# Will this change to a Trainium2 kernel pass its check?

The kernel runs 3 model parts in a row (gpt2xl, stablelm, starcoder3) on the 8 cores of one Trainium2 chip. It is written with Tile and Bass and kept as a source tree under src/, which a build step joins into one file. The check builds it, runs it in the instruction-level simulator with the race detector on, and compares the outputs with a reference. The source before the change passes.

## The change

~~~diff
--- a/src/common/consts.py
+++ b/src/common/consts.py
@@ -36,5 +36,7 @@
     nc.gpsimd.memset(stage, 1.0)
     nc.gpsimd.affine_select(stage, stage, [[-16, 8], [-1, 16]], ALU.is_equal, 0.0, base=0, channel_multiplier=1)
     nc.vector.memset(m.pick, 0.0)
-    nc.vector.tensor_reduce(m.pick[:, 32:48], stage.rearrange("p r a -> p a r"), mybir.AxisListType.X, ALU.max)
+    nc.vector.tensor_reduce(m.pick[:, 48:64], stage.rearrange("p r a -> p a r"), mybir.AxisListType.X, ALU.max)
+def rows_of(m, first, n):
+    return m.pick[:, 48 - first:48 - first + n]
 
--- a/src/common/norm.py
+++ b/src/common/norm.py
@@ -16,10 +16,10 @@
     s.last(m.dve, st, mv)
     return mark
 def scales(m, s, mv, eps, mark):
-    g, n = m.nc.gpsimd, mv.shape[0]
+    g, lo, n = m.nc.gpsimd, mv.start_partition(), mv.shape[0]
     m.pool.wait(mark)
     m.pool.wait(m.pool.tick(g.tensor_scalar(mv[:, 1:2], mv[:, 1:2], eps, None, ALU.add)))
-    m.pool.wait(m.pool.tick(g.tensor_tensor(mv[:, 2:3], mv[:, 1:2], m.minus_half[0:n, :], ALU.pow)))
+    m.pool.wait(m.pool.tick(g.tensor_tensor(mv[:, 2:3], mv[:, 1:2], m.minus_half[lo:lo + n, :], ALU.pow)))
     mark = m.pool.tick(g.tensor_scalar(mv[:, 3:4], mv[:, 0:1], mv[:, 2:3], -1.0, ALU.mult, ALU.mult))
     s.last(m.pool, mv, m.minus_half)
     return mark
--- a/src/common/tables.py
+++ b/src/common/tables.py
@@ -7,12 +7,12 @@
     m.ones = p("ones", "K", 768, [128, 128])
     m.cols1 = p("cols1", "K", 1024, [128, 64], F32)
     m.cols2 = p("cols2", "K", 1280, [128, 80], F32)
-    m.pick = p("pick", "K", 1600, [128, 80])
+    m.pick = p("pick", "K", 4032, [128, 112])
     m.minus_half = p("minus_half", "K", 1792, [128, 1], F32)
     m.warm = p("warm", "K", 2304, [128, 1], F32)
-    m.stage2 = p("stage2", "K", 4032, [80, 128])
+    m.stage2 = p("stage2", "H", 768, [80, 128])
     m.silu_free = [(), ()]
-    m.y0all = [m.nc.dram_tensor(f"y0all{h}", [8, 48, 1600], BF16)[:, :, :] for h in range(2)]
+    m.y0all = [m.nc.dram_tensor(f"y0all{n}", [8, rows, 1600], BF16)[:, :, :] for n, rows in enumerate((32, 64))]
     m.y1all = m.nc.dram_tensor("y1all", [8, 32, 2048], BF16)[:, :, :]
     m.y2all = m.nc.dram_tensor("y2all", [24, 3072], BF16)[:, :]
 
--- a/src/gpt2xl/config.py
+++ b/src/gpt2xl/config.py
@@ -6,7 +6,9 @@
 FF = 800
 FT = 7
 CHUNKS = [(n * 400, 400) for n in range(4)]
-HALVES = [(0, 48), (64, 112)]
+ROWS = 96
+def place(b):
+    return (b - 2) % 6
 def krows(k):
     return min(128, D - 128 * k)
 def frows(f):
--- a/src/gpt2xl/down.py
+++ b/src/gpt2xl/down.py
@@ -1,7 +1,7 @@
 from src.common import flip
 from src.gpt2xl import config as c
 def run(m, s, b, banks):
-    nc, at, hid = m.nc, 128 * (b % 3), m.hid[b // 3]
+    nc, at, hid = m.nc, 128 * (c.place(b) % 3), m.hid[c.place(b) // 3]
     for n, (a, size) in enumerate(c.CHUNKS):
         m.pe.wait(*banks[n].freed)
         for f in range(6):
--- a/src/gpt2xl/exchanges.py
+++ b/src/gpt2xl/exchanges.py
@@ -1,20 +1,22 @@
 from src.gpt2xl import config as c
 def scatter_mix(m, x, half):
-    lo, hi = c.HALVES[half]
-    x.scatter(m.mixown[lo:hi, :, :], m.mix[half][:, :, 0:192], "R (S a) i f -> S (i a) R f")
-    x.scatter(m.mix24[lo:hi, :, :], m.mix[half][:, :, 192:256], "R (S a) i f -> S (i a) R f")
+    for blocks in ((0, 2), (2, 3)) if not half else ((0, 3),):
+        lo = 16 * c.place(3 * half + blocks[0])
+        hi = lo + 16 * (blocks[1] - blocks[0])
+        src = m.mix[half][:, blocks[0]:blocks[1], :]
+        x.scatter(m.mixown[lo:hi, :, :], src[:, :, 0:192], "R (S a) i f -> S (i a) R f")
+        x.scatter(m.mix24[lo:hi, :, :], src[:, :, 192:256], "R (S a) i f -> S (i a) R f")
 def gather_h2(m, x):
     for h in range(2):
-        x.gather(m.h2T[h].rearrange("p r k t -> p r (k t)"), m.h2own[h].rearrange("p k t -> p (k t)"), "R p f -> S p R f")
+        x.gather(m.h2T[h].rearrange("p r k t -> p r (k t)"), m.h2own[:, h].rearrange("p k t -> p (k t)"), "R p f -> S p R f")
 def scatter_part(m, x, b):
     x.scatter(m.recv[b], m.part[b], "R (S a) n -> S (R a) n")
-def send_y0(m, x, half):
-    lo, hi = c.HALVES[half]
-    x.to_rank0(m.y0all[half], lambda rank: m.y0all[half][rank, :, :], m.y0[lo:hi, :])
-    m.nc.sync.dma_start(m.y0all[half][0, :, :], m.y0[lo:hi, :])
-def store_y0(m, half):
-    for i in range(3):
-        at = 384 * half + 128 * i
-        m.nc.sync.dma_start(m.outs[0][at:at + 128, :].rearrange("(r a) n -> r a n", r=8), m.y0all[half][:, 16 * i:16 * i + 16, :],
-                            cond=m.pid == 0)
+def send_y0(m, x, n):
+    lo, hi = ((64, 96), (0, 64))[n]
+    x.to_rank0(m.y0all[n], lambda rank: m.y0all[n][rank, :, :], m.y0[lo:hi, :])
+    m.nc.sync.dma_start(m.y0all[n][0, :, :], m.y0[lo:hi, :])
+def store_y0(m, n):
+    for i, b in enumerate(((0, 1), (2, 3, 4, 5))[n]):
+        m.nc.sync.dma_start(m.outs[0][128 * b:128 * b + 128, :].rearrange("(r a) n -> r a n", r=8),
+                            m.y0all[n][:, 16 * i:16 * i + 16, :], cond=m.pid == 0, max_dma_last_dim=1600)
 
--- a/src/gpt2xl/finish.py
+++ b/src/gpt2xl/finish.py
@@ -1,18 +1,19 @@
 from concourse import mybir
 from src.common import gemm
+from src.common.consts import rows_of
 from src.gpt2xl import config as c
 ALU = mybir.AluOpType
-def run(m, s, half, banks, chunks, after=None):
-    lo, hi = c.HALVES[half]
-    for n, (a, size) in enumerate(chunks):
-        bank = banks[n % len(banks)]
-        ps = bank.f32[lo:hi, 0:size]
-        pairs = [(m.pick[:, 32 - 16 * i:80 - 16 * i], m.recv[3 * half + i][:, a:a + size]) for i in range(3)]
+def run(m, s, blocks, banks, chunks, after=None):
+    lo, n = 16 * c.place(blocks[0]), 16 * len(blocks)
+    for i, (a, size) in enumerate(chunks):
+        bank = banks[i % len(banks)]
+        ps = bank.f32[lo:lo + n, 0:size]
+        pairs = [(rows_of(m, 16 * j, n), m.recv[b][:, a:a + size]) for j, b in enumerate(blocks)]
         m.dve.wait(gemm.chain(m, s, ps, bank, pairs))
-        mark = m.dve.tick(m.nc.vector.tensor_tensor(m.y0[lo:hi, a:a + size], ps, m.xres[lo:hi, a:a + size], ALU.add))
+        mark = m.dve.tick(m.nc.vector.tensor_tensor(m.y0[lo:lo + n, a:a + size], ps, m.xres[lo:lo + n, a:a + size], ALU.add))
         bank.freed = (mark,)
         s.last(m.dve, bank.f32, m.xres, m.y0)
         if after:
-            mark = after(n, a, size, mark)
+            mark = after(i, a, size, mark)
     return mark
 
--- a/src/gpt2xl/loads.py
+++ b/src/gpt2xl/loads.py
@@ -16,9 +16,9 @@
 def owned(m, s):
     parts = []
     for b in range(c.BLOCKS):
-        lo = 16 * (b % 3) + 64 * (b // 3)
+        lo = 16 * c.place(b)
         parts.append((m.xown[lo:lo + 16, :], m.ins["gpt2xl_x"][bass.ds(m.pid * 16 + 128 * b, 16), :]))
-    return m.stream.load(s, m.xown, parts), m.stream.load(s, m.rowb, [(m.rowb, m.ins["gpt2xl_b_o"][None, :].partition_broadcast(112))])
+    return m.stream.load(s, m.xown, parts), m.stream.load(s, m.rowb, [(m.rowb, m.ins["gpt2xl_b_o"][None, :].partition_broadcast(96))])
 def bias_down(m, s):
-    return m.stream.load(s, m.rowd, [(m.rowd, m.ins["gpt2xl_b_down"][None, :].partition_broadcast(112))])
+    return m.stream.load(s, m.rowd, [(m.rowd, m.ins["gpt2xl_b_down"][None, :].partition_broadcast(96))])
 
--- a/src/gpt2xl/norm2.py
+++ b/src/gpt2xl/norm2.py
@@ -5,20 +5,18 @@
 ALU = mybir.AluOpType
 CUT = 900
 def run(m, s, stats_mark, banks):
-    st, mv = m.st[0][0:112, :, :], m.mv[0][0:112, :]
+    st, mv = m.st[0][0:c.ROWS, :, :], m.mv[0][0:c.ROWS, :]
     mark = norm.aggregate(m, s, st, mv, 4, stats_mark)
     mark = norm.scales(m, s, mv, c.EPS, mark)
     ready = [norm.centred(m, s, line, m.xhat2[:, a:b], m.xres[:, a:b], mv, mark)
              for line, a, b in ((m.dve, 0, CUT), (m.act, CUT, c.D))]
     m.pool.wait(mark)
-    pad = [m.pool.tick(m.nc.gpsimd.memset(t[64:128, 12, :], 0.0)) for t in m.h2own]
-    s.last(m.pool, *m.h2own)
-    tiles = [(128 * k, c.krows(k)) for k in range(c.KT)]
+    pad = m.pool.tick(m.nc.gpsimd.memset(m.h2own[64:128, :, 12, :], 0.0))
+    s.last(m.pool, m.h2own)
     gains, biases = columns(m, 30, 43)
-    for h, (lo, hi) in enumerate(c.HALVES):
-        ps = flip.transposes(m, s, m.xhat2[lo:hi, :], tiles, banks[2 * h:2 * h + 2], 9, *ready)
-        dst = lambda k, t=m.h2own[h]: t[0:c.krows(k), k, :]
-        flip.scaled(m, s, ps, dst, gains, biases, *pad)
+    ps = flip.transposes(m, s, m.xhat2, [(128 * k, c.krows(k)) for k in range(c.KT)], banks, 9, *ready)
+    ps = [(t.rearrange("p (h t) -> p h t", h=2), mark, bank) for t, mark, bank in ps]
+    flip.scaled(m, s, ps, lambda k: m.h2own[0:c.krows(k), :, k, :], gains, biases, pad)
     return ready
 def with_bias(m, s, loaded, ready):
     m.pool.settle()
--- a/src/gpt2xl/plan.py
+++ b/src/gpt2xl/plan.py
@@ -10,26 +10,26 @@
     m.xhat = [p(f"centred{i}", "F", 3072 + 3200 * i, [128, c.D]) for i in range(3)]
     m.PT = [p(f"PT{i}", "F", 7680 + 4608 * i, [128, 6, c.HALF]) for i in range(2)]
     m.mix = [p(f"mix{h}", "F", 16896 + 1536 * h, [128, 3, 256]) for h in range(2)]
-    m.mixown = p("mixown", "F", 0, [112, 8, 192])
-    m.mix24 = p("mix24", "F", 3072, [112, 8, 64])
-    m.mixT = p("mixT", "F", 4096, [128, c.KT, 112])
-    m.xhat2 = p("xhat2", "F", 7680, [112, c.D])
-    m.h2own = [p(f"h2own{h}", "F", 10880 + 1248 * h, [128, c.KT, 48]) for h in range(2)]
+    m.mixown = p("mixown", "F", 0, [96, 8, 192])
+    m.mix24 = p("mix24", "F", 3072, [96, 8, 64])
+    m.mixT = p("mixT", "F", 4096, [128, c.KT, 96])
+    m.xhat2 = p("xhat2", "F", 7680, [96, c.D])
+    m.h2own = p("h2own", "F", 10880, [128, 2, c.KT, 48])
     m.part = [p(f"part{b}", "F", 3200 * b, [128, c.D]) for b in range(c.BLOCKS)]
     m.QT = [p(f"QT{h}", "G", 3072 * h, [128, c.SLOTS, c.HALF]) for h in range(2)]
     m.KTr = [p(f"KTr{h}", "G", 6144 + 3072 * h, [128, c.SLOTS, c.HALF]) for h in range(2)]
     m.V = p("V", "G", 12288, [128, c.BLOCKS, c.SLOTS, 65])
     m.hid = [p(f"hid{h}", "G", 5376 * h, [128, c.FT, c.HALF]) for h in range(2)]
-    m.y0 = p("y0own", "G", 10752, [112, c.D])
-    m.xres = p("xres", "H", 0, [112, c.D], F32)
+    m.y0 = p("y0own", "G", 10752, [96, c.D])
+    m.xres = p("xres", "H", 0, [96, c.D], F32)
     m.wo = p("wo", "A", 0, [128, c.KT, c.D])
     m.wup = p("wup", "B", 0, [128, c.KT, c.FF])
     m.wdn = p("wdn", "B", 20800, [128, 6, c.D])
     m.wdn6 = p("wdn6", "B", 40000, [128, 400])
     m.wup6 = p("wup6", "F", 13408, [128, c.KT, 128])
-    m.xown = p("xown", "D", 0, [112, c.D])
-    m.rowb = p("rowb", "D", 3200, [112, c.D])
-    m.rowd = p("rowd", "G", 10752, [112, c.D])
+    m.xown = p("xown", "D", 0, [96, c.D])
+    m.rowb = p("rowb", "D", 3200, [96, c.D])
+    m.rowd = p("rowd", "G", 10752, [96, c.D])
     m.stage1 = p("stage1", "H", 0, [26, 128])
     m.stage1b = p("stage1b", "H", 256, [4, 128])
     m.stage1c = p("stage1c", "H", 512, [33, 128])
--- a/src/gpt2xl/project.py
+++ b/src/gpt2xl/project.py
@@ -3,17 +3,12 @@
 from src.gpt2xl import config as c
 ALU = mybir.AluOpType
 def residual(m, s, free, loaded):
-    g = m.nc.gpsimd
     m.pool.settle()
-    m.pool.wait(free)
-    m.pool.wait(m.pool.tick(g.memset(m.xres[32:64, :], 0.0)), *loaded)
-    for lo, hi in c.HALVES:
-        m.pool.settle()
-        mark = m.pool.tick(g.tensor_tensor(m.xres[lo:hi, :], m.xown[lo:hi, :], m.rowb[lo:hi, :], ALU.add))
+    m.pool.wait(free, *loaded)
+    m.pool.tick(m.nc.gpsimd.tensor_tensor(m.xres, m.xown, m.rowb, ALU.add))
     s.last(m.pool, m.xres, m.xown, m.rowb)
-    return mark
 def turned(m, s, banks):
-    nc, n = m.nc, 112
+    nc, n = m.nc, c.ROWS
     pad = m.pool.tick(nc.gpsimd.memset(m.mixT[64:128, 12, :], 0.0))
     s.last(m.pool, m.mixT)
     flat = m.mixown.rearrange("p r f -> p (r f)")
@@ -29,14 +24,14 @@
     nc = m.nc
     for n, (a, size) in enumerate(c.CHUNKS):
         bank = banks[n]
-        ps = bank.f32[0:112, 0:size]
+        ps = bank.f32[0:c.ROWS, 0:size]
         pairs = [(m.mixT[:, k, :], m.wo[:, k, a:a + size]) for k in range(c.KT)]
         m.dve.wait(gemm.chain(m, s, ps, bank, pairs, *ready))
         mark = m.dve.tick(nc.vector.tensor_tensor(m.xres[:, a:a + size], ps, m.xres[:, a:a + size], ALU.add))
         bank.freed = (mark,)
         s.last(m.dve, bank.f32)
         m.dve.wait(mark)
-        mark = m.dve.tick(nc.vector.bn_stats(m.st[0][0:112, n, :], m.xres[:, a:a + size]))
+        mark = m.dve.tick(nc.vector.bn_stats(m.st[0][0:c.ROWS, n, :], m.xres[:, a:a + size]))
     s.last(m.dve, m.xres, m.st[0])
     return mark
 
--- a/src/schedule.py
+++ b/src/schedule.py
@@ -33,10 +33,6 @@
         rows = loads.owned(m, s)
         keys3.load(m, s, m.Kn, "k_past")
         weights(m, s, [(m.wg, "stablelm_w_gate"), (m.wu, "stablelm_w_up")])
-        for t in (m.mixown, m.mix24):
-            m.pool.tick(m.nc.gpsimd.memset(t[32:64, :, :], 0.0))
-        s.last(m.pool, m.mixown, m.mix24)
-        m.pool.settle()
         constants3.signed_sine(m, s)
         pads.later(m, s)
         staged = consts.turned(m, s, m.stage1c, m.cols1, 30, 33, m.bank[6])
@@ -70,51 +66,62 @@
     exchanges.scatter_part(m, x, b)
 def gpt2xl_down(m, x):
     low, high = m.bank[0:4], m.bank[4:8]
-    for b in range(4):
+    for b in range(3):
         block(m, x, b, (high, low)[b % 2])
     centred = {}
     def sums(s):
-        mark = finish.run(m, s, 0, high, c2.STATS, enter2.statistics(m, s))
+        mark = finish.run(m, s, (0, 1), low, c2.STATS, enter2.statistics(m, s))
         centred[0] = enter2.centre(m, s, mark)
-    block(m, x, 4, low, sums)
+    block(m, x, 3, low, sums)
     with section(m, "turn2") as s:
         enter2.turn(m, s, centred[0], m.bank[4])
     enter2.gather(m, x)
     enter3.gather_residual(m, x)
     exchanges.send_y0(m, x, 0)
-    block(m, x, 5, m.bank[5:8] + m.bank[0:1])
+    block(m, x, 4, high)
+    exchanges.store_y0(m, 0)
+    block(m, x, 5, low)
 def stablelm_up(m, x):
     with section(m, "hidden_a") as s:
-        for f in range(4):
-            hidden2.run(m, s, f, m.bank[1 + 2 * (f % 2):3 + 2 * (f % 2)])
+        for f in range(3):
+            hidden2.run(m, s, f, m.bank[4 + 2 * (f % 2):6 + 2 * (f % 2)])
             if not f:
-                after = m.pe.mark()
-                weights(m, s, [(m.w3[:, :, 0:384], "starcoder3_w_q"), (m.w3[:, :, 384:416], "starcoder3_w_k"), (m.w3[:, :, 416:448], "starcoder3_w_v")], after)
+                names = ((m.w3[:, :, 0:384], "w_q"), (m.w3[:, :, 384:416], "w_k"), (m.w3[:, :, 416:448], "w_v"))
+                weights(m, s, [(t, "starcoder3_" + name) for t, name in names], m.pe.mark())
                 m.stream.load(s, m.b3, [(m.b3[:, a:a + n], m.ins["starcoder3_" + name][None, :]) for a, name, n in ((0, "b_q", 384), (384, "b_k", 32), (416, "b_v", 32))])
                 m.stream.load(s, m.bo3, [(m.bo3, m.ins["starcoder3_b_o"][None, :])])
     with section(m, "finish_b") as s:
-        finish.run(m, s, 1, m.bank[5:8], c1.CHUNKS)
+        finish.run(m, s, (2, 3, 4, 5), m.bank[0:4], c1.CHUNKS)
     exchanges.send_y0(m, x, 1)
-    exchanges.store_y0(m, 0)
     with section(m, "hidden_b") as s:
-        for f in range(4, c2.FT):
-            hidden2.run(m, s, f, m.bank[1 + 2 * (f % 2):3 + 2 * (f % 2)])
+        for f in range(3, c2.FT):
+            hidden2.run(m, s, f, m.bank[4 + 2 * (f % 2):6 + 2 * (f % 2)])
         down2.pad(m, s)
 def stablelm_down(m, x):
-    with section(m, "down2_0") as s:
-        weights(m, s, [(m.wo3, "starcoder3_w_o")])
-        down2.run(m, s, 0, m.bank[4:8])
-    enter3.gather_parts(m, x)
-    with section(m, "down2_1") as s:
-        down2.run(m, s, 1, m.bank[0:4])
-    down2.scatter(m, x)
+    for n in range(4):
+        with section(m, f"down2_{n}") as s:
+            if not n:
+                weights(m, s, [(m.wo3, "starcoder3_w_o")])
+            down2.chunk(m, s, 0, n, m.bank[n])
+        enter3.gather_parts(m, x, n)
+    down2.scatter(m, x, 0)
+    with section(m, "rows3") as s:
+        for n in range(2):
+            down2.chunk(m, s, 1, n, m.bank[4 + n])
+        mark = enter3.rows(m, s, m.bank[0:4])
+        m.sp.wait(mark)
+        ready = enter3.centre(m, s, mark)
+        for n in range(2, 4):
+            down2.chunk(m, s, 1, n, m.bank[4 + n])
+    exchanges.store_y0(m, 1)
+    return ready
 def starcoder3(m, x):
-    with section(m, "enter3") as s:
-        mark = enter3.rows(m, s, m.bank[4:8])
-        ready = enter3.centre(m, s, mark)
+    ready = stablelm_down(m, x)
+    with section(m, "project3") as s:
         h3 = enter3.turn(m, s, ready, m.bank[0])
         project3.run(m, s, h3, m.bank[1])
     project3.scatter(m, x)
+    down2.scatter(m, x, 1)
     with section(m, "finish2") as s:
         down2.finish(m, s, m.bank[2:6])
     down2.send(m, x)
@@ -122,13 +129,12 @@
         ready = rotary3.run(m, s, m.bank[0])
         past, new = m.bank[1:3], m.bank[3]
         views, marks = scores3.raw(m, s, ready, past, new)
+        m.sp.wait(marks[1])
         mark = scores3.minus_max(m, s, views, marks, new, past, m.bank[0])
         marks = scores3.exponentials(m, s, views, mark, new, past)
-        m.sp.wait(marks[0])
         values3.run(m, s, marks, m.bank[4], m.bank[5])
+    down2.store(m)
     values3.gather(m, x)
-    exchanges.store_y0(m, 1)
-    down2.store(m)
     with section(m, "output3") as s:
         output3.run(m, s, m.bank[6])
     output3.send(m, x)
@@ -141,7 +147,7 @@
 def run(m):
     prologue(m)
     gpt2xl_attention(m)
-    phase(m, 6, [m.mixown, m.mix24, *m.h2T], gpt2xl_middle)
+    phase(m, 8, [m.mixown, m.mix24, *m.h2T], gpt2xl_middle)
     phase(m, 11, [*m.recv, m.h1T, m.y0odd, *m.y0all], gpt2xl_down, stablelm_up)
-    phase(m, 10, [m.p16, m.p8, *m.recv2, m.q72, m.kn, m.vn, m.mixall, m.y1all, m.y2all], stablelm_down, starcoder3)
+    phase(m, 19, [*m.p16, *m.p8, *m.recv2, m.q72, m.kn, m.vn, m.mixall, m.y1all, m.y2all], starcoder3)
 
--- a/src/stablelm/down.py
+++ b/src/stablelm/down.py
@@ -1,36 +1,40 @@
 from concourse import mybir
 from src.common import flip, gemm
+from src.common.consts import rows_of
 from src.stablelm import config as c
 ALU = mybir.AluOpType
-def run(m, s, j, banks, *ready):
-    n = 64 if j else 128
-    for i, (bank, (a, size)) in enumerate(zip(banks, c.CHUNKS)):
-        ps = bank.f32[0:n, 0:size]
-        pairs = [(m.hid2[0:c.frows(f), f, 128 * j:128 * j + n], m.wd2[0:c.frows(f), f, a:a + size]) for f in range(c.FT)]
-        mark = gemm.chain(m, s, ps, bank, pairs, *ready)
-        flip.copied(m, s, (m.dve, m.act)[i % 2], m.part2[j][0:n, a:a + size], ps, mark, bank)
+OWN = slice(64, 96)
+def chunk(m, s, j, n, bank):
+    a, rows = 512 * n, 64 if j else 128
+    ps = bank.f32[0:rows, :]
+    pairs = [(m.hid2[0:c.frows(f), f, 128 * j:128 * j + rows], m.wd2[0:c.frows(f), f, a:a + 512]) for f in range(c.FT)]
+    out = m.part2[4][0:rows, a:a + 512] if j else m.part2[n]
+    flip.copied(m, s, (m.dve, m.act)[n % 2], out, ps, gemm.chain(m, s, ps, bank, pairs), bank)
 def pad(m, s):
-    m.pool.tick(m.nc.gpsimd.memset(m.part2[1][64:128, :], 0.0))
-    s.last(m.pool, m.part2[1])
-def scatter(m, x):
-    for j in range(2):
-        x.scatter(m.recv2[j], m.part2[j], "R (S a) n -> S (R a) n")
+    m.pool.settle()
+    m.pool.tick(m.nc.gpsimd.memset(m.part2[4][64:128, :], 0.0))
+    s.last(m.pool, m.part2[4])
+def scatter(m, x, j):
+    for n in range(4) if not j else (4,):
+        out = m.recv2[0][:, 512 * n:512 * n + 512] if not j else m.recv2[1]
+        x.scatter(out, m.part2[n], "R (S a) n -> S (R a) n")
 def finish(m, s, banks):
+    y = m.y0[OWN, :]
     for bank, (a, size) in zip(banks, c.CHUNKS):
-        ps = bank.f32[0:32, 0:size]
-        pairs = [(m.pick[:, 32 - 16 * j:64 - 16 * j], m.recv2[j][:, a:a + size]) for j in range(2)]
+        ps = bank.f32[OWN, 0:size]
+        pairs = [(rows_of(m, 16 * j, 32), m.recv2[j][:, a:a + size]) for j in range(2)]
         m.dve.wait(gemm.chain(m, s, ps, bank, pairs))
         cut = min(size, c.DIN - a)
-        mark = m.dve.tick(m.nc.vector.tensor_tensor(m.y1[:, a:a + cut], ps[:, 0:cut], m.y0[0:32, a:a + cut], ALU.add))
+        mark = m.dve.tick(m.nc.vector.tensor_tensor(m.y1[OWN, a:a + cut], ps[:, 0:cut], y[:, a:a + cut], ALU.add))
         if cut < size:
-            mark = m.dve.tick(m.nc.vector.tensor_tensor(m.y1[:, a + cut:a + size], ps[:, cut:size], m.y0[0:32, 0:size - cut], ALU.add))
+            mark = m.dve.tick(m.nc.vector.tensor_tensor(m.y1[OWN, a + cut:a + size], ps[:, cut:size], y[:, 0:size - cut], ALU.add))
         bank.freed = (mark,)
         s.last(m.dve, bank.f32, m.y1, m.y0)
 def send(m, x):
-    x.to_rank0(m.y1all, lambda rank: m.y1all[rank, :, :], m.y1)
-    m.nc.sync.dma_start(m.y1all[0, :, :], m.y1)
+    x.to_rank0(m.y1all, lambda rank: m.y1all[rank, :, :], m.y1[OWN, :])
+    m.nc.sync.dma_start(m.y1all[0, :, :], m.y1[OWN, :])
 def store(m):
     for j, owners in ((0, 8), (1, 4)):
         m.nc.sync.dma_start(m.outs[1][128 * j:128 * j + 16 * owners, :].rearrange("(r a) n -> r a n", a=16),
-                            m.y1all[0:owners, 16 * j:16 * j + 16, :], cond=m.pid == 0)
+                            m.y1all[0:owners, 16 * j:16 * j + 16, :], cond=m.pid == 0, max_dma_last_dim=2048)
 
--- a/src/stablelm/enter.py
+++ b/src/stablelm/enter.py
@@ -2,24 +2,25 @@
 from src.common import norm
 from src.stablelm import config as c
 ALU = mybir.AluOpType
+OWN = slice(64, 96)
 def statistics(m, s):
     def after(n, a, size, mark):
         m.dve.wait(mark)
-        mark = m.dve.tick(m.nc.vector.bn_stats(m.st2[:, n, :], m.y0[0:32, a:a + size]))
+        mark = m.dve.tick(m.nc.vector.bn_stats(m.st2[OWN, n, :], m.y0[OWN, a:a + size]))
         s.last(m.dve, m.st2, m.y0)
         return mark
     return after
 def centre(m, s, mark):
-    mark = norm.aggregate(m, s, m.st2, m.mv2, 4, mark, again=1)
-    mark = norm.scales(m, s, m.mv2, c.EPS, mark)
-    return (norm.centred(m, s, m.dve, m.xhatl[:, 0:1600], m.y0[0:32, :], m.mv2, mark),
-            norm.centred(m, s, m.act, m.xhatl[:, 1600:2048], m.y0[0:32, 0:448], m.mv2, mark))
+    st, mv, out, y = m.st2[OWN, :, :], m.mv2[OWN, :], m.xhatl[OWN, :], m.y0[OWN, :]
+    mark = norm.scales(m, s, mv, c.EPS, norm.aggregate(m, s, st, mv, 4, mark, again=1))
+    return (norm.centred(m, s, m.dve, out[:, 0:1600], y, mv, mark),
+            norm.centred(m, s, m.act, out[:, 1600:2048], y[:, 0:448], mv, mark))
 def turn(m, s, ready, bank):
     nc = m.nc
     ps = bank.bf16[:, 0:512]
     m.pe.wait(*ready, *bank.freed)
     for k in range(c.KT):
-        inst = nc.tensor.transpose(ps[:, 32 * k:32 * k + 32], m.xhatl[:, 128 * k:128 * k + 128], m.ident[0:32, 0:32])
+        inst = nc.tensor.transpose(ps[:, 32 * k:32 * k + 32], m.xhatl[OWN, 128 * k:128 * k + 128], m.ident[OWN, OWN])
     mark = m.pe.tick(inst)
     s.last(m.pe, m.xhatl, m.ident, bank.f32)
     gain, bias = (m.cols2[:, a:a + 16].unsqueeze(2).to_broadcast([128, 16, 16]) for a in (0, 16))
--- a/src/stablelm/plan.py
+++ b/src/stablelm/plan.py
@@ -5,15 +5,15 @@
     m.wg = p("wg", "C", 0, [128, c.KT, c.FF])
     m.wu = p("wu", "C", 22528, [128, c.KT, c.FF])
     m.wd2 = p("wd2", "A", 0, [128, c.FT, c.D])
-    m.xhatl = p("xhatl", "F", 4096, [32, c.D])
-    m.h1own = [p(f"h1own{j}", "F", 8192 + 512 * j, [128, c.KT, 16]) for j in range(2)]
+    m.xhatl = p("xhatl", "F", 2048, [96, c.D])
+    m.h1own = [p(f"h1own{j}", "G", 13952 + 512 * j, [128, c.KT, 16]) for j in range(2)]
     m.h1T = p("h1T", "B", 0, [128, 16, 256])
     m.gained = p("gained", "F", 0, [128, 2, 256], F32)
-    m.part2 = [p(f"part2{j}", "B", 8448 + 4096 * j, [128, c.D]) for j in range(2)]
+    m.part2 = [p(f"part2{n}", "B", 8448 + 1024 * n, [128, 512]) for n in range(4)] + [p("part24", "B", 12544, [128, c.D])]
     m.hid2 = p("hid2", "G", 0, [128, c.FT, c.T])
     m.silu = [p(f"silu{i}", "G", 2304 + 768 * i, [128, c.T], F32) for i in range(2)]
     m.recv2 = [p(f"recv2{j}", "F", 9600 + 4096 * j, [128, c.D]) for j in range(2)]
-    m.y1 = p("y1own", "G", 4096, [32, c.D])
-    m.st2 = p("st2", "K", 1824, [32, 5, 6], F32)
-    m.mv2 = p("mv2", "K", 2272, [32, 4], F32)
+    m.y1 = p("y1own", "G", 4096, [96, c.D])
+    m.st2 = p("st2", "K", 1824, [96, 5, 6], F32)
+    m.mv2 = p("mv2", "K", 2272, [96, 4], F32)
 
--- a/src/starcoder3/enter.py
+++ b/src/starcoder3/enter.py
@@ -1,36 +1,37 @@
 from concourse import bass, mybir
-from src.common import gemm, norm
+from src.common import norm
+from src.common.consts import rows_of
 from src.starcoder3 import config as c
 ALU = mybir.AluOpType
-def gather_parts(m, x):
-    x.gather(m.p16, m.part2[0][1:33:2, :], "R p n -> S (R p) n")
-    x.gather(m.p8, m.part2[0][33:49:2, :], "R p n -> S (R p) n")
+def gather_parts(m, x, n):
+    x.gather(m.p16[n], m.part2[n][1:33:2, :], "R p n -> S (R p) n")
+    x.gather(m.p8[n], m.part2[n][33:49:2, :], "R p n -> S (R p) n")
 def gather_residual(m, x):
-    x.gather(m.y0odd, m.y0[1:16:2, :], "R p n -> S (R p) n")
+    x.gather(m.y0odd, m.y0[65:80:2, :], "R p n -> S (R p) n")
 def rows(m, s, banks):
-    nc = m.nc
+    nc, one, odd = m.nc, m.ident[0:24, 0:24], m.y0odd[0:24, :]
     for n, bank in enumerate(banks):
         a = 512 * n
-        ps = bank.f32[0:24, :]
-        pairs = [(m.pick[:, 32:56], m.p16[:, a:a + 512]), (m.pick8, m.p8[:, a:a + 512])]
-        m.dve.wait(gemm.chain(m, s, ps, bank, pairs))
-        cut = min(512, 1600 - a)
-        mark = m.dve.tick(nc.vector.tensor_tensor(m.x3[:, a:a + cut], ps[:, 0:cut], m.y0odd[0:24, a:a + cut], ALU.add))
+        ps, cut = bank.f32[0:24, :], min(512, 1600 - a)
+        m.pe.wait(*bank.freed)
+        nc.tensor.matmul(ps, rows_of(m, 0, 24), m.p16[n], start=True, stop=False)
+        nc.tensor.matmul(ps, m.pick8, m.p8[n], start=False, stop=False)
         if cut < 512:
-            mark = m.dve.tick(nc.vector.tensor_tensor(m.x3[:, a + cut:a + 512], ps[:, cut:512], m.y0odd[0:24, 0:512 - cut], ALU.add))
+            nc.tensor.matmul(ps[:, cut:512], one, odd[:, 0:512 - cut], start=False, stop=False)
+        m.act.wait(m.pe.tick(nc.tensor.matmul(ps[:, 0:cut], one, odd[:, a:a + cut], start=False, stop=True)))
+        s.last(m.pe, bank.f32, m.pick, m.pick8, m.p16[n], m.p8[n], m.y0odd, m.ident)
+        mark = m.act.tick(nc.scalar.copy(m.x3[:, a:a + 512], ps))
         bank.freed = (mark,)
-        s.last(m.dve, bank.f32, m.y0odd)
+        s.last(m.act, bank.f32, m.x3)
         m.dve.wait(mark)
         mark = m.dve.tick(nc.vector.bn_stats(m.st3[:, n, :], m.x3[:, a:a + 512]))
     s.last(m.dve, m.x3, m.st3)
     return mark
 def centre(m, s, mark):
-    m.pool.wait(mark)
+    mark = norm.scales(m, s, m.mv3, c.EPS, norm.aggregate(m, s, m.st3, m.mv3, 4, mark, again=2))
+    ready = [norm.centred(m, s, line, m.xhat3[:, a:b], m.x3[:, a:b], m.mv3, mark) for line, a, b in ((m.dve, 0, 1280), (m.act, 1280, 2048))]
     whole = m.pool.tick(m.nc.gpsimd.tensor_copy(m.x3[:, 2048:3072], m.x3[:, 0:1024]))
     s.last(m.pool, m.x3)
-    mark = norm.aggregate(m, s, m.st3, m.mv3, 4, mark, again=2)
-    mark = norm.scales(m, s, m.mv3, c.EPS, mark)
-    ready = [norm.centred(m, s, line, m.xhat3[:, a:b], m.x3[:, a:b], m.mv3, mark) for line, a, b in ((m.dve, 0, 1280), (m.act, 1280, 2048))]
     m.stream.load(s, m.x3own, [(m.x3own, m.x3[:, bass.ds(m.pid * 384, 384)])], whole, reads=(m.x3,))
     return ready
 def turn(m, s, ready, bank):
--- a/src/starcoder3/plan.py
+++ b/src/starcoder3/plan.py
@@ -8,8 +8,8 @@
     m.y0odd = p("y0odd", "B", 16896, [64, 1600])
     m.w3 = p("w3", "B", 20800, [128, c.KT, 448])
     m.wo3 = p("wo3", "C", 0, [128, c.KT, 384])
-    m.p16 = p("p16", "D", 0, [128, 2048])
-    m.p8 = p("p8", "D", 4096, [64, 2048])
+    m.p16 = [p(f"p16{n}", "D", 1024 * n, [128, 512]) for n in range(4)]
+    m.p8 = [p(f"p8{n}", "D", 4096 + 1024 * n, [64, 512]) for n in range(4)]
     m.x3 = p("x3", "D", 8192, [24, c.D])
     m.xhat3 = p("xhat3", "D", 14336, [24, 2048])
     m.y3 = p("y3", "D", 0, [24, 384])
~~~

## Review

Nothing has been printed yet beyond the diff, which moves pick and stage2, reorders rows of y0 and splits part2 and p16. This first look asks which classes and functions the files of src/common define.

~~~text
$ grep -rnE '^(def|class) |^    def ' src/common
src/common/flip.py:4:def transposes(m, s, src, tiles, banks, split, *ready):
src/common/flip.py:21:def scaled(m, s, flipped, dst, gains, biases, *free, first=None):
src/common/flip.py:37:def copied(m, s, line, dst, ps, mark, bank, *free):
src/common/norm.py:4:def stats(m, s, src, chunks, st, mv, ready, again=0):
src/common/norm.py:10:def aggregate(m, s, st, mv, n, mark, again=0):
src/common/norm.py:18:def scales(m, s, mv, eps, mark):
src/common/norm.py:26:def centred(m, s, line, out, src, mv, *ready):
src/common/arena.py:16:class Bank:
src/common/arena.py:17:    def __init__(self, nc, n):
src/common/arena.py:21:class Arena:
src/common/arena.py:22:    def __init__(self, nc):
src/common/arena.py:28:    def place(self, name, zone, at, shape, dtype=BF16):
src/common/gemm.py:1:def chain(m, s, out, bank, pairs, *ready, before=None):
src/common/lines.py:2:class Line:
src/common/lines.py:3:    def __init__(self, m, name, engine, step=1):
src/common/lines.py:6:    def tick(self, inst):
src/common/lines.py:10:    def wait(self, *marks):
src/common/lines.py:16:    def mark(self):
src/common/lines.py:18:    def settle(self):
src/common/lines.py:20:class Section:
src/common/lines.py:21:    def __init__(self, m, serial):
src/common/lines.py:23:    def last(self, line, *tensors):
src/common/lines.py:27:    def fill(self, done):
src/common/lines.py:35:def section(m, name):
src/common/lines.py:43:def make(m):
src/common/stream.py:3:class Stream:
src/common/stream.py:4:    def __init__(self, m):
src/common/stream.py:8:    def load(self, s, dst, parts, *after, reads=(), by=None):
src/common/stream.py:18:def tiled(dst, src):
src/common/tables.py:2:def place(m):
src/common/consts.py:5:def make(m):
src/common/consts.py:16:def rows(queue, stage, vector, at, n):
src/common/consts.py:21:def columns(m, stage, cols, n, bank):
src/common/consts.py:25:def turned(m, s, stage, cols, at, n, bank, *ready):
src/common/consts.py:34:def pick(m, stage):
src/common/exchange.py:4:class Phase:
src/common/exchange.py:5:    def __init__(self, m, cc):
src/common/exchange.py:7:    def slot(self):
src/common/exchange.py:10:    def gather(self, out, src, pattern, **sizes):
src/common/exchange.py:14:    def scatter(self, out, src, pattern, **sizes):
(42 lines in all)
~~~

The listing named the common files: arena.py places memory, lines.py orders the engines, exchange.py holds the collectives. This read asks how arena.py maps zones to bytes.

~~~text
$ cat -n src/common/arena.py | sed -n '1,60p'
1	from concourse import mybir
2	BF16, F32 = mybir.dt.bfloat16, mybir.dt.float32
3	P = 128
4	SLAB = 212_800
5	ZONE = dict(
6	    A=0,
7	    B=41_600,
8	    C=84_800,
9	    D=129_856,
10	    E=149_824,
11	    F=166_720,
12	    G=186_688,
13	    H=202_112,
14	    K=208_512,
15	)
16	class Bank:
17	    def __init__(self, nc, n):
18	        self.f32 = nc.alloc_psum_tensor(f"bank{n}", [P, 512], F32)[:]
19	        self.bf16 = self.f32.bitcast(BF16)
20	        self.freed = ()
21	class Arena:
22	    def __init__(self, nc):
23	        self.nc = nc
24	        self.base = (nc.sbuf_base + 31) // 32 * 32
25	        self.slab = nc.alloc_sbuf_tensor("slab", [P, SLAB], mybir.dt.uint8)
26	        self.bank = [Bank(nc, n) for n in range(8)]
27	        self.whole = {b.f32.tensor.name: b.f32 for b in self.bank}
28	    def place(self, name, zone, at, shape, dtype=BF16):
29	        size = 4 if dtype == F32 else 2
30	        for n in shape[1:]:
31	            size *= n
32	        start = ZONE[zone] + at
33	        assert start % 32 == 0 and start + size <= SLAB, (name, start, size)
34	        t = self.nc.alloc_sbuf_tensor_at(name, list(shape), dtype, offset=self.base + start)[:]
35	        self.whole[t.tensor.name] = t
36	        return t
~~~

The listing of src/common also pointed to lines.py, where Line, Section and section are defined. This read asks how a section ends, what s.last does, and what the waits of one engine on another rest on.

~~~text
$ cat -n src/common/lines.py | sed -n '1,60p'
1	from contextlib import contextmanager
2	class Line:
3	    def __init__(self, m, name, engine, step=1):
4	        self.name, self.e, self.sem, self.step = name, engine, m.tc.alloc_semaphore("line_" + name), step
5	        self.n, self.seen, self.part = 0, {}, None
6	    def tick(self, inst):
7	        inst.then_inc(self.sem, self.step)
8	        self.n += self.step
9	        return self, self.n, self.part
10	    def wait(self, *marks):
11	        for mark in marks:
12	            if mark is None or mark[2] != self.part or self.seen.get(mark[0].name, 0) >= mark[1]:
13	                continue
14	            self.seen[mark[0].name] = mark[1]
15	            self.e.wait_ge(mark[0].sem, mark[1])
16	    def mark(self):
17	        return self, self.n, self.part
18	    def settle(self):
19	        self.wait(self.mark())
20	class Section:
21	    def __init__(self, m, serial):
22	        self.m, self.ends, self.serial = m, {}, serial
23	    def last(self, line, *tensors):
24	        for t in tensors:
25	            name = t.tensor.name
26	            self.ends.setdefault(name, [self.m.arena.whole[name], {}])[1][line.name] = (line, line.n)
27	    def fill(self, done):
28	        for t, by in self.ends.values():
29	            for line, n in by.values():
30	                done.setdefault((line.sem, n), []).append(t)
31	        for line in self.m.lines:
32	            if line.n:
33	                done.setdefault((line.sem, line.n), [])
34	@contextmanager
35	def section(m, name):
36	    done, s = {}, Section(m, m.sections)
37	    m.sections += 1
38	    for line in m.lines:
39	        line.n, line.seen, line.part = 0, {}, s.serial
40	    with m.tc.tile_critical(name=name, done=done):
41	        yield s
42	        s.fill(done)
43	def make(m):
44	    nc = m.nc
45	    m.sections = 0
46	    m.pe, m.act, m.dve, m.pool, m.sp = (
47	        Line(m, n, e) for n, e in (("pe", nc.tensor), ("act", nc.scalar), ("dve", nc.vector), ("pool", nc.gpsimd), ("sp", nc.sync)))
48	    m.lines = [m.pe, m.act, m.dve, m.pool, m.sp]
~~~

The listing showed no schedule file in src/common, but the diff names src/schedule.py. This read asks in what order sections and exchanges stand before the change, and what prologue does.

~~~text
$ cat -n src/schedule.py | sed -n '1,80p'
1	from src.common import consts, exchange
2	from src.common.lines import section
3	from src.common.stream import tiled
4	from src.gpt2xl import attention, down, exchanges, finish, front, loads, norm2, pads, project, up, vectors
5	from src.gpt2xl import config as c1
6	from src.stablelm import config as c2
7	from src.stablelm import down as down2
8	from src.stablelm import enter as enter2
9	from src.stablelm import hidden as hidden2
10	from src.starcoder3 import constants as constants3
11	from src.starcoder3 import enter as enter3
12	from src.starcoder3 import keys as keys3
13	from src.starcoder3 import output as output3
14	from src.starcoder3 import project as project3
15	from src.starcoder3 import rotary as rotary3
16	from src.starcoder3 import scores as scores3
17	from src.starcoder3 import values as values3
18	def weights(m, s, names, *after):
19	    for dst, name in names:
20	        m.stream.load(s, dst, tiled(dst, m.ins[name]), *after)
21	def prologue(m):
22	    front.start(m)
23	    vectors.first(m)
24	    consts.make(m)
25	    scratch = m.mixT.rearrange("p k t -> p (k t)")
26	    consts.pick(m, scratch[:, 0:128].rearrange("p (r a) -> p r a", r=8))
27	    constants3.pick8(m, scratch[0:64, 128:192].rearrange("p (r a) -> p r a", r=8))
28	    constants3.make(m)
29	    pads.first(m)
30	def gpt2xl_attention(m):
31	    front.run(m)
32	    with section(m, "own") as s:
33	        rows = loads.owned(m, s)
34	        keys3.load(m, s, m.Kn, "k_past")
35	        weights(m, s, [(m.wg, "stablelm_w_gate"), (m.wu, "stablelm_w_up")])
36	        for t in (m.mixown, m.mix24):
37	            m.pool.tick(m.nc.gpsimd.memset(t[32:64, :, :], 0.0))
38	        s.last(m.pool, m.mixown, m.mix24)
39	        m.pool.settle()
40	        constants3.signed_sine(m, s)
41	        pads.later(m, s)
42	        staged = consts.turned(m, s, m.stage1c, m.cols1, 30, 33, m.bank[6])
43	        consts.turned(m, s, m.stage2, m.cols2, 0, 80, m.bank[7])
44	        project.residual(m, s, staged, rows)
45	def gpt2xl_middle(m, x):
46	    state = ({}, {}, {})
47	    attention.run_a(m, state)
48	    exchanges.scatter_mix(m, x, 0)
49	    attention.run_b(m, state)
50	    exchanges.scatter_mix(m, x, 1)
51	    with section(m, "project") as s:
52	        rowd = loads.bias_down(m, s)
53	        mixT = project.turned(m, s, m.bank[0:2])
54	        pads.repeated(m, s)
55	        mark = project.multiply(m, s, mixT, m.bank[2:6])
56	        ready = norm2.run(m, s, mark, m.bank[6:8] + m.bank[0:2])
57	        norm2.with_bias(m, s, (rowd,), ready)
58	    exchanges.gather_h2(m, x)
59	    with section(m, "keys") as s:
60	        keys3.turn(m, s, m.bank[2:6])
61	    with section(m, "up0") as s:
62	        up.run(m, s, 0, m.bank[0:4], lambda mark: (weights(m, s, [(m.wd2, "stablelm_w_down")], mark), keys3.load(m, s, m.V3, "v_past")))
63	    with section(m, "up1") as s:
64	        up.run(m, s, 1, m.bank[0:4])
65	def block(m, x, b, banks, before=None):
66	    with section(m, f"down{b}") as s:
67	        if before:
68	            before(s)
69	        down.run(m, s, b, banks)
70	    exchanges.scatter_part(m, x, b)
71	def gpt2xl_down(m, x):
72	    low, high = m.bank[0:4], m.bank[4:8]
73	    for b in range(4):
74	        block(m, x, b, (high, low)[b % 2])
75	    centred = {}
76	    def sums(s):
77	        mark = finish.run(m, s, 0, high, c2.STATS, enter2.statistics(m, s))
78	        centred[0] = enter2.centre(m, s, mark)
79	    block(m, x, 4, low, sums)
80	    with section(m, "turn2") as s:
~~~

Line 42 to 44 of src/schedule.py keep the mark of stage1c alone, and residual gets it; inside a section order is manual. Hazards so far: stage2 in H under xres without its own wait; pick past K 4032. Which mark does consts.turned return, and when is stage2 read?

~~~text
$ cat -n src/common/consts.py | sed -n '1,45p'
1	from concourse import mybir
2	from src.common.arena import BF16, F32
3	ALU = mybir.AluOpType
4	NEVER = -1e30
5	def make(m):
6	    g = m.nc.gpsimd
7	    g.memset(m.ident, 1.0)
8	    g.affine_select(m.ident, m.ident, [[-1, 128]], ALU.is_equal, 0.0, base=0, channel_multiplier=1)
9	    g.memset(m.mask_qk, 0.0)
10	    g.affine_select(m.mask_qk, m.mask_qk, [[-1, 128]], ALU.is_ge, NEVER, base=0, channel_multiplier=1)
11	    g.memset(m.mask_kq, 0.0)
12	    g.affine_select(m.mask_kq, m.mask_kq, [[1, 128]], ALU.is_ge, NEVER, base=0, channel_multiplier=-1)
13	    g.memset(m.ones, 1.0)
14	    g.memset(m.minus_half, -0.5)
15	    m.nc.scalar.activation(m.warm, m.minus_half, mybir.ActivationFunctionType.Exp)
16	def rows(queue, stage, vector, at, n):
17	    full = n // 128
18	    queue.dma_start(stage[at:at + full, :], vector[0:full * 128].rearrange("(r c) -> r c", c=128))
19	    if n % 128:
20	        queue.dma_start(stage[at + full:at + full + 1, 0:n % 128], vector[full * 128:n][None, :])
21	def columns(m, stage, cols, n, bank):
22	    nc = m.nc
23	    nc.tensor.transpose(m.bank[bank].bf16[:, 0:n], stage[0:n, :], m.ident[0:n, 0:n])
24	    nc.vector.tensor_copy(cols[:, 0:n], m.bank[bank].bf16[:, 0:n])
25	def turned(m, s, stage, cols, at, n, bank, *ready):
26	    ps = bank.bf16[:, 0:n]
27	    m.pe.wait(*ready, *bank.freed)
28	    m.dve.wait(m.pe.tick(m.nc.tensor.transpose(ps, stage[0:n, :], m.ident[0:n, 0:n])))
29	    mark = m.dve.tick(m.nc.vector.tensor_copy(cols[:, at:at + n], ps))
30	    bank.freed = (mark,)
31	    s.last(m.pe, stage, m.ident, bank.f32)
32	    s.last(m.dve, cols, bank.f32)
33	    return mark
34	def pick(m, stage):
35	    nc = m.nc
36	    nc.gpsimd.memset(stage, 1.0)
37	    nc.gpsimd.affine_select(stage, stage, [[-16, 8], [-1, 16]], ALU.is_equal, 0.0, base=0, channel_multiplier=1)
38	    nc.vector.memset(m.pick, 0.0)
39	    nc.vector.tensor_reduce(m.pick[:, 32:48], stage.rearrange("p r a -> p a r"), mybir.AxisListType.X, ALU.max)
~~~

src/schedule.py passes staged into project.residual as its free mark, while rows holds the loads. This read asks what residual and turned wait for before the change in src/gpt2xl/project.py, and on which engine xres is written first.

~~~text
$ cat -n src/gpt2xl/project.py | sed -n '1,45p'
1	from concourse import mybir
2	from src.common import flip, gemm
3	from src.gpt2xl import config as c
4	ALU = mybir.AluOpType
5	def residual(m, s, free, loaded):
6	    g = m.nc.gpsimd
7	    m.pool.settle()
8	    m.pool.wait(free)
9	    m.pool.wait(m.pool.tick(g.memset(m.xres[32:64, :], 0.0)), *loaded)
10	    for lo, hi in c.HALVES:
11	        m.pool.settle()
12	        mark = m.pool.tick(g.tensor_tensor(m.xres[lo:hi, :], m.xown[lo:hi, :], m.rowb[lo:hi, :], ALU.add))
13	    s.last(m.pool, m.xres, m.xown, m.rowb)
14	    return mark
15	def turned(m, s, banks):
16	    nc, n = m.nc, 112
17	    pad = m.pool.tick(nc.gpsimd.memset(m.mixT[64:128, 12, :], 0.0))
18	    s.last(m.pool, m.mixT)
19	    flat = m.mixown.rearrange("p r f -> p (r f)")
20	    ps = flip.transposes(m, s, flat, [(128 * k, 128) for k in range(12)], banks, 8)
21	    last = banks[1].bf16[0:64, 4 * n:5 * n]
22	    mark = m.pe.tick(nc.tensor.transpose(last, m.mix24[:, 0, :], m.ident[0:n, 0:n]))
23	    s.last(m.pe, m.mix24, banks[1].f32)
24	    a = flip.copied(m, s, m.dve, m.mixT[:, 0:8, :], banks[0].bf16[:, 0:8 * n].rearrange("p (k t) -> p k t", t=n), ps[0][1], banks[0])
25	    b = flip.copied(m, s, m.act, m.mixT[:, 8:12, :], banks[1].bf16[:, 0:4 * n].rearrange("p (k t) -> p k t", t=n), mark, banks[1])
26	    b = flip.copied(m, s, m.act, m.mixT[0:64, 12, :], last, mark, banks[1])
27	    return a, b, pad
28	def multiply(m, s, ready, banks):
29	    nc = m.nc
30	    for n, (a, size) in enumerate(c.CHUNKS):
31	        bank = banks[n]
32	        ps = bank.f32[0:112, 0:size]
33	        pairs = [(m.mixT[:, k, :], m.wo[:, k, a:a + size]) for k in range(c.KT)]
34	        m.dve.wait(gemm.chain(m, s, ps, bank, pairs, *ready))
35	        mark = m.dve.tick(nc.vector.tensor_tensor(m.xres[:, a:a + size], ps, m.xres[:, a:a + size], ALU.add))
36	        bank.freed = (mark,)
37	        s.last(m.dve, bank.f32)
38	        m.dve.wait(mark)
39	        mark = m.dve.tick(nc.vector.bn_stats(m.st[0][0:112, n, :], m.xres[:, a:a + size]))
40	    s.last(m.dve, m.xres, m.st[0])
41	    return mark
~~~

Line 7 to 12 of project.py wait on pool, the stage1c mark and loaded; line 43 of schedule.py discards the stage2 mark, and stage2 at H 768 lies under xres, 6400 bytes at H 0. This read asks which mark stream.load returns, and whether it could imply the stage2 transpose.

~~~text
$ cat -n src/common/stream.py | sed -n '1,40p'
1	from src.common.lines import Line
2	RING = 8
3	class Stream:
4	    def __init__(self, m):
5	        self.m, self.n = m, 0
6	        self.slots = [Line(m, f"load{i}", None, step=16) for i in range(RING)]
7	        m.lines += self.slots
8	    def load(self, s, dst, parts, *after, reads=(), by=None):
9	        slot, line = self.slots[self.n % RING], by or self.m.sp
10	        self.n += 1
11	        if slot.n:
12	            line.wait(slot.mark())
13	        line.wait(*after)
14	        for to, src in parts:
15	            mark = slot.tick(line.e.dma_start(to, src))
16	        s.last(slot, dst, *reads)
17	        return mark
18	def tiled(dst, src):
19	    n, rest = divmod(src.shape[0], 128)
20	    parts = [(dst[:, 0:n, :], src[0:n * 128, :].rearrange("(k p) n -> p k n", p=128))]
21	    return parts + ([(dst[0:rest, n, :], src[n * 128:, :])] if rest else [])
~~~

Whether a section orders its own instructions decides the stage2 hazard. This grep asks where the documentation describes tile_critical.

~~~text
$ grep -rnE 'tile_critical|[Rr]ace detect|happens-before|vector clock' docs
(library or docs, not printed)
~~~

The documentation grep pointed to docs/trainium-docs/programming-models/02-tile.md, lines 118 to 140, on tile_critical. What orders instructions inside the section?

~~~text
$ cat -n docs/trainium-docs/programming-models/02-tile.md | sed -n '116,170p'
(library or docs, not printed)
~~~

02-tile.md says body instructions get no waits between them, so xres against the stage2 transpose looks open. loads.owned supplies rows, which residual waits for as loaded besides staged, and the diff showed owned and bias_down but not the rest of loads.py. This read asks for the whole of loads.py, to see whether any load there waits for a PE or DVE mark.

~~~text
$ cat -n src/gpt2xl/loads.py | sed -n '1,30p'
1	from concourse import bass
2	from src.common.stream import tiled
3	from src.gpt2xl import config as c
4	def x(m, s, b, by=None):
5	    return m.stream.load(s, m.xt[b], [(m.xt[b], m.ins["gpt2xl_x"][128 * b:128 * b + 128, :])], by=by)
6	def heads(m, s, dst, name):
7	    w = m.ins["gpt2xl_" + name]
8	    return m.stream.load(s, dst, tiled(dst[:, :, 0:192], w[:, bass.ds(m.pid * 192, 192)]) + tiled(dst[:, :, 192:256], w[:, 1536:1600]))
9	def up(m, s):
10	    m.stream.load(s, m.wup, tiled(m.wup, m.ins["gpt2xl_w_up"]))
11	def big(m, s, *x_read):
12	    w = m.ins["gpt2xl_w_down"]
13	    m.stream.load(s, m.wdn, tiled(m.wdn, w[0:768, :]))
14	    m.stream.load(s, m.wdn6, [(m.wdn6[32 * n:32 * n + 32, :], w[768:800, 400 * n:400 * n + 400]) for n in range(4)])
15	    m.stream.load(s, m.wo, tiled(m.wo, m.ins["gpt2xl_w_o"]), *x_read)
16	def owned(m, s):
17	    parts = []
18	    for b in range(c.BLOCKS):
19	        lo = 16 * (b % 3) + 64 * (b // 3)
20	        parts.append((m.xown[lo:lo + 16, :], m.ins["gpt2xl_x"][bass.ds(m.pid * 16 + 128 * b, 16), :]))
21	    return m.stream.load(s, m.xown, parts), m.stream.load(s, m.rowb, [(m.rowb, m.ins["gpt2xl_b_o"][None, :].partition_broadcast(112))])
22	def bias_down(m, s):
23	    return m.stream.load(s, m.rowd, [(m.rowd, m.ins["gpt2xl_b_down"][None, :].partition_broadcast(112))])
~~~

loads.owned passes its DMAs no PE or DVE mark to wait for. The diff moves the sp wait in attend3 from exponentials marks[0] to raw marks[1]. This read asks whether marks[1] exists in scores.raw, and which mark it is, since sp now waits for it.

~~~text
$ cat -n src/starcoder3/scores.py | sed -n '1,60p'
1	from concourse import mybir
2	from src.starcoder3 import config as c
3	ACT = mybir.ActivationFunctionType
4	ALU = mybir.AluOpType
5	AX = mybir.AxisListType
6	SPLIT = (7, 4)
7	def raw(m, s, ready, past, new):
8	    nc, marks, views = m.nc, [], []
9	    m.pe.wait(ready, *new.freed)
10	    for g in range(2):
11	        nc.tensor.matmul(new.f32[0:3, 36 * g:36 * g + 36], m.kT3[:, g, :], m.qT3[:, 36 * g:36 * g + 36], start=not g, stop=False,
12	                         skip_group_check=True)
13	    marks.append(m.pe.tick(nc.tensor.matmul(new.f32[0:3, 0:72], m.ident[0:3, 0:3], m.mask3.rearrange("p g t h -> p (g t h)"),
14	                                            start=False, stop=False, skip_group_check=True)))
15	    for i, n in enumerate(SPLIT):
16	        view = past[i].f32[:, 0:72 * n].rearrange("p (j n) -> p j n", n=72)
17	        m.pe.wait(*past[i].freed)
18	        for j in range(n):
19	            for a in range(c.PAIRS):
20	                inst = nc.tensor.matmul(view[:, j, 12 * a:12 * a + 12], m.KT3[:, a, 7 * i + j, :], m.qT3[:, 12 * a:12 * a + 12],
21	                                        start=j == 0 and a == 0, stop=False, skip_group_check=True)
22	        marks.append(m.pe.tick(inst))
23	        views.append(view)
24	    s.last(m.pe, m.KT3, m.qT3, m.kT3, m.ident, m.mask3, new.f32, *(b.f32 for b in past))
25	    return views, marks
26	def minus_max(m, s, views, marks, new, past, turn):
27	    nc, v = m.nc, m.nc.vector
28	    m.act.wait(marks[0])
29	    snb = m.act.tick(nc.scalar.copy(m.snb, new.f32[0:3, 0:72]))
30	    s.last(m.act, m.snb, new.f32)
31	    for i in range(2):
32	        m.dve.wait(marks[1 + i])
33	        mark = m.dve.tick(v.tensor_reduce(m.mx3[i], views[i].rearrange("p j n -> p n j"), AX.X, ALU.max))
34	    m.dve.wait(mark)
35	    mark = m.dve.tick(v.tensor_tensor(m.mx3[2], m.mx3[0], m.mx3[1], ALU.max))
36	    m.pe.wait(snb, mark, *turn.freed)
37	    nc.tensor.transpose(turn.bf16[0:72, 0:128], m.mx3[2], m.ident)
38	    m.dve.wait(m.pe.tick(nc.tensor.transpose(turn.bf16[0:72, 128:131], m.snb, m.ident[0:3, 0:3])))
39	    mark = m.dve.tick(v.tensor_reduce(m.neg72, turn.bf16[0:72, 0:131], AX.X, ALU.max, negate=True))
40	    turn.freed = (mark,)
41	    m.dve.wait(mark)
42	    mark = m.dve.tick(v.tensor_scalar(m.diag, m.ident[0:72, 0:72], m.neg72, None, ALU.mult))
43	    s.last(m.pe, m.mx3[2], m.snb, m.ident, turn.f32)
44	    s.last(m.dve, m.neg72, m.diag, m.ident, turn.f32, *m.mx3, *(b.f32 for b in past))
45	    return mark
46	def exponentials(m, s, views, mark, new, past):
47	    nc, out = m.nc, []
48	    m.pe.wait(mark)
49	    for i, n in enumerate(SPLIT):
50	        m.act.wait(m.pe.tick(nc.tensor.matmul(views[i], m.ones[0:72, :], m.diag.unsqueeze(1).to_broadcast([72, n, 72]),
51	                                              start=False, stop=True, skip_group_check=True)))
52	        out.append(m.act.tick(nc.scalar.activation(m.P3[:, 7 * i:7 * i + n, :], views[i], ACT.Exp, scale=c.SCALE)))
53	        past[i].freed = (out[-1],)
54	    ps = new.f32[0:3, 0:72]
55	    m.act.wait(m.pe.tick(nc.tensor.matmul(ps, m.ones[0:72, 0:3], m.diag, start=False, stop=True, skip_group_check=True)))
56	    out.append(m.act.tick(nc.scalar.activation(m.pnew, ps, ACT.Exp, scale=c.SCALE)))
57	    new.freed = (out[-1],)
58	    s.last(m.pe, m.ones, m.diag, new.f32, *(b.f32 for b in past))
59	    s.last(m.act, m.P3, m.pnew, new.f32, *(b.f32 for b in past))
60	    return out
~~~

raw has marks[1]. Does the check report stage2 against xres?

## Verdict

1. The change moves stage2 from K 4032 to H 768. With shape [80, 128] in bf16 it takes 256 bytes, H 768 to 1024. xres lies at H 0 with 1600 * 4 = 6400 bytes, so rows 0 to 79 of both share those bytes.
2. Before, zone K kept stage2 apart from xres; of stage1c and stage2 only stage1c, at H 512 to 768, lay under xres, and staged (schedule.py line 42) is the mark of its copy.
3. Now section own transposes stage2 on PE (schedule.py line 43, consts.py line 28), and its mark is discarded. residual then writes all of xres on pool after its own settle, staged and the marks of the xown and rowb loads. staged is the DVE mark made before the stage2 transpose is issued. loads.py lines 16 to 21 give those loads no PE or DVE wait.
4. 02-tile.md says that Tile puts no waits between the instructions of a section's body. Nothing orders the PE read of stage2 before the pool write of xres.
5. Other hazards: pick ends at K 4256, inside the slab; raw has marks[1]. Still open: xhatl over part0 and part1, which weighs less.
6. The unordered pair weighs most: a data race.

Forecast: data race.

## The check

~~~text
tile_stack_gpt2xl_stablelm_starcoder3.py: 42 modules, 1414 lines
E   concourse.bass_interp.WorkerRaceCondition: Worker process crashed during simulation: 1 (exit code 1), 2 (exit code 1), 3 (exit code 1), 4 (exit code 1), 5 (exit code 1), 6 (exit code 1), 7 (exit code 1), 8 (exit code 1)
E   Worker 1 raised bass_rust.RaceCondition: Single-core race (core 0)
E   WRITE(timed_kernel/xres_149) without proper synchronization with prior op READ(timed_kernel/stage2_103) which is PE instruction #264, but this WRITE is only synchronized with PE instructions through #263.
E   Prior Instruction I-979 :  PE Matmult wait:S[line_dve]>=56 out=[dt.bfloat16@bank7_set:[[1024, 128], [1, 80]]] in=[dt.bfloat16@timed_kernel/ident_94_set:[[128, 80], [1, 80]], dt.bfloat16@timed_kernel/stage2_103_set:[[128, 80], [1, 128]]] start_tensor_calc=True stop_tensor_calc=True is_transpose=True tile_size=(128, 128) tile_position=(0, 0)  update:S[line_pe]++1 layer=timed_kernel
E   Current Instruction I-986 :  PL TensorTensor wait:S[DMAHW0_88]>=16 out=[dt.float32@timed_kernel/xres_149_set:[[1600, 96], [1, 1600]]] in=[dt.bfloat16@timed_kernel/xown_155_set:[[1600, 96], [1, 1600]], dt.bfloat16@timed_kernel/rowb_156_set:[[1600, 96], [1, 1600]]] op=AluOpType.add  update:S[line_pool]++1 layer=timed_kernel
E   Prior READ AP: PhysicalAccessPattern(ap=[[128, 80], [1, 128]], offset=0, dtype=dt.bfloat16, dynamic_ap_info=None, memref='timed_kernel/stage2_103', memsetref='timed_kernel/stage2_103_set', shape_register=None, bass_ap=None)
E   Current WRITE AP: PhysicalAccessPattern(ap=[[1600, 96], [1, 1600]], offset=0, dtype=dt.float32, dynamic_ap_info=None, memref='timed_kernel/xres_149', memsetref='timed_kernel/xres_149_set', shape_register=None, bass_ap=None)
E   Shadow view of prior READ:457
E   Shadow view of current WRITE:679
E   Prior Instruction Traceback:
E     File "test_sim_stack_gpt2xl_stablelm_starcoder3.py", line 1161, in test_tile_stack_gpt2xl_stablelm_starcoder3
E       _rtest()
E     File "test_sim_stack_gpt2xl_stablelm_starcoder3.py", line 867, in test_tile_stack_gpt2xl_stablelm_starcoder3
E       _ret = tile_stack_gpt2xl_stablelm_starcoder3_kernel(tc, ins, outs)
E     File "src/main.py:30, in tile_stack_gpt2xl_stablelm_starcoder3_kernel
E       schedule__run(m)
E     File "src/schedule.py:149, in schedule__run
E       schedule__gpt2xl_attention(m)
E     File "src/schedule.py:39, in schedule__gpt2xl_attention
E       common_consts__turned(m, s, m.stage2, m.cols2, 0, 80, m.bank[7])
E     File "src/common/consts.py:28, in common_consts__turned
E       m.dve.wait(m.pe.tick(m.nc.tensor.transpose(ps, stage[0:n, :], m.ident[0:n, 0:n])))
E   Current Instruction Traceback:
E     File "test_sim_stack_gpt2xl_stablelm_starcoder3.py", line 1161, in test_tile_stack_gpt2xl_stablelm_starcoder3
E       _rtest()
E     File "test_sim_stack_gpt2xl_stablelm_starcoder3.py", line 867, in test_tile_stack_gpt2xl_stablelm_starcoder3
E       _ret = tile_stack_gpt2xl_stablelm_starcoder3_kernel(tc, ins, outs)
E     File "src/main.py:30, in tile_stack_gpt2xl_stablelm_starcoder3_kernel
E       schedule__run(m)
E     File "src/schedule.py:149, in schedule__run
E       schedule__gpt2xl_attention(m)
E     File "src/schedule.py:40, in schedule__gpt2xl_attention
E       gpt2xl_project__residual(m, s, staged, rows)
E     File "src/gpt2xl/project.py:8, in gpt2xl_project__residual
E       m.pool.tick(m.nc.gpsimd.tensor_tensor(m.xres, m.xown, m.rowb, gpt2xl_project__ALU.add))
E   caused by RuntimeError: in instruction I-986: OpDebugInfo(OpDebugInfoData { op_name: None, tensorizer_id: None, filename: Some("tile_stack_gpt2xl_stablelm_starcoder3.py"), lineno: Some(684), bass_funcname: Some("gpt2xl_project__residual"), kernel_name: Some("test_tile_stack_gpt2xl_stablelm_starcoder3:timed_kernel"), 
E   (The other workers' errors are in this exception's `raised`, and on stderr.)
1 failed
~~~

## Finding the cause

The run ended in a RaceCondition: the pool write of xres_149, synchronised with PE through #263, against the PE read #264 of stage2_103. What do the lines of section own in the changed src/schedule.py read now?

~~~text
$ cat -n src/schedule.py | sed -n '30,42p'
30	def gpt2xl_attention(m):
31	    front.run(m)
32	    with section(m, "own") as s:
33	        rows = loads.owned(m, s)
34	        keys3.load(m, s, m.Kn, "k_past")
35	        weights(m, s, [(m.wg, "stablelm_w_gate"), (m.wu, "stablelm_w_up")])
36	        constants3.signed_sine(m, s)
37	        pads.later(m, s)
38	        staged = consts.turned(m, s, m.stage1c, m.cols1, 30, 33, m.bank[6])
39	        consts.turned(m, s, m.stage2, m.cols2, 0, 80, m.bank[7])
40	        project.residual(m, s, staged, rows)
41	def gpt2xl_middle(m, x):
42	    state = ({}, {}, {})
~~~

The message puts the write at line 8 of the changed src/gpt2xl/project.py. How does residual there take its free and loaded marks, so that the mark of the stage2 copy can take the place of staged?

~~~text
$ cat -n src/gpt2xl/project.py | sed -n '1,16p'
1	from concourse import mybir
2	from src.common import flip, gemm
3	from src.gpt2xl import config as c
4	ALU = mybir.AluOpType
5	def residual(m, s, free, loaded):
6	    m.pool.settle()
7	    m.pool.wait(free, *loaded)
8	    m.pool.tick(m.nc.gpsimd.tensor_tensor(m.xres, m.xown, m.rowb, ALU.add))
9	    s.last(m.pool, m.xres, m.xown, m.rowb)
10	def turned(m, s, banks):
11	    nc, n = m.nc, c.ROWS
12	    pad = m.pool.tick(nc.gpsimd.memset(m.mixT[64:128, 12, :], 0.0))
13	    s.last(m.pool, m.mixT)
14	    flat = m.mixown.rearrange("p r f -> p (r f)")
15	    ps = flip.transposes(m, s, flat, [(128 * k, 128) for k in range(12)], banks, 8)
16	    last = banks[1].bf16[0:64, 4 * n:5 * n]
~~~

Line 38 of src/schedule.py keeps staged from the stage1c copy, line 39 drops the mark of the stage2 copy, and residual waits for free and loaded at line 7. This patch asks whether passing the later DVE mark cures the race and what the check then reports.

The check names the Pool TensorTensor that writes xres at project.py line 8 against the PE transpose of stage2 (consts.py line 28, PE instruction #264), while Pool is synchronized with PE through #263. tables.py now places stage2 at H 768, inside xres at H 0. In section own, schedule.py line 38 turns stage1c and keeps its mark as staged; line 39 turns stage2 and discards the mark. residual waits for staged, which follows the first transpose, so Pool may overwrite stage2 while PE still has to read it. The placement line of stage2 in the change set this off; in zone K the two tensors shared no bytes. The stage2 mark is the later DVE tick, so a wait for it covers both transposes.

~~~diff
--- a/src/schedule.py
+++ b/src/schedule.py
@@ -35,8 +35,8 @@
         weights(m, s, [(m.wg, "stablelm_w_gate"), (m.wu, "stablelm_w_up")])
         constants3.signed_sine(m, s)
         pads.later(m, s)
-        staged = consts.turned(m, s, m.stage1c, m.cols1, 30, 33, m.bank[6])
-        consts.turned(m, s, m.stage2, m.cols2, 0, 80, m.bank[7])
+        consts.turned(m, s, m.stage1c, m.cols1, 30, 33, m.bank[6])
+        staged = consts.turned(m, s, m.stage2, m.cols2, 0, 80, m.bank[7])
         project.residual(m, s, staged, rows)
 def gpt2xl_middle(m, x):
     state = ({}, {}, {})
~~~

The race between the stage2 transpose and the xres write should be gone, because Pool then waits for the second DVE copy, which follows both PE transposes. The check will likely pass as a whole; the order of part sends against xhatl in zone F remains unread and is the likeliest place for a further failure.

~~~text
tile_stack_gpt2xl_stablelm_starcoder3.py: 42 modules, 1414 lines
Relative error of output 0 in the simulator: 3.959e-03
Relative error of output 1 in the simulator: 5.571e-03
Relative error of output 2 in the simulator: 6.178e-03
1 passed
~~~

## Why

In src/common/tables.py the change moves stage2 from zone K to H 768, under xres, which starts at H 0 with 6400 bytes per row. Section own of src/schedule.py transposes stage1c and keeps its copy's mark as staged, then transposes stage2 and drops that copy's mark. residual in src/gpt2xl/project.py waits for staged, so Pool's write of xres was synchronized with PE only through #263, while the stage2 transpose was #264: a RaceCondition. The patch passes residual the mark of the stage2 copy instead, and the check then passed, which isolates the missing wait.

In these versions, residual's writes of xres held where its free mark came from the copy of the last staging tile under xres that section own transposes, and failed where the mark came from stage1c's copy while stage2, also under xres, was transposed later in the code.

Read before the verdict: src/common/arena.py:1-60, src/common/lines.py:1-60, src/schedule.py:1-80, src/common/consts.py:1-45, src/gpt2xl/project.py:1-45, src/common/stream.py:1-40, docs/trainium-docs/programming-models/02-tile.md:116-170, src/gpt2xl/loads.py:1-30, src/starcoder3/scores.py:1-60.
